# Will this change to a Trainium2 kernel pass its check?

The kernel runs 4 model parts in a row (moonenc, mixerb, ret350, qwenmoe) on the 8 cores of one Trainium2 chip. It is written with Tile and Bass and kept as a source tree under src/, which a build step joins into one file. The check builds it, runs it in the instruction-level simulator with the race detector on, and compares the outputs with a reference. The source before the change passes.

## The change

~~~diff
--- a/src/qwenmoe/norm.py
+++ b/src/qwenmoe/norm.py
@@ -3,14 +3,16 @@
 from src.common.tokens import BLOCK
 from src.qwenmoe.config import EPS, KC, ROWS, WIDTH, Y
 def emit(k):
-    nc, sq, r, mine = k.nc, k.buf("qw.sq"), k.buf("qw.r"), k.buf("qw.hTm")
+    nc, sq, r, n = k.nc, k.buf("qw.sq"), k.buf("qw.r"), KC // 2
     x = k.buf("y2T")[:, :, 0:ROWS]
     nc.vector.tensor_tensor(sq[:], x, x, op=ALU.mult)
     rms_columns(k, r[:], sq[:], 0, 6, EPS)
     pairs = lambda v: v.rearrange("p c (h a) -> p c h a", h=2)
-    spread = r[:].rearrange("p (h a) -> p h a", h=2).unsqueeze(1).to_broadcast([128, KC, 2, 16])
-    nc.vector.tensor_tensor(mine[:].rearrange("p c (a h) -> p c h a", h=2), pairs(x), spread, op=ALU.mult)
-    k.exchange.gather(k.buf("qw.hT")[:].rearrange("p r c t -> p r (c t)"), mine[:].rearrange("p c t -> p (c t)"), "R p f -> S p R f")
+    spread = r[:].rearrange("p (h a) -> p h a", h=2).unsqueeze(1).to_broadcast([128, n, 2, 16])
+    for i in range(2):
+        mine = k.buf(f"qw.hTm{i}")
+        nc.vector.tensor_tensor(mine[:].rearrange("p c (a h) -> p c h a", h=2), pairs(x[:, n * i : n * (i + 1), :]), spread, op=ALU.mult)
+        k.exchange.gather(k.buf(f"qw.hT{i}")[:].rearrange("p r c t -> p r (c t)"), mine[:].rearrange("p c t -> p (c t)"), "R p f -> S p R f")
     k.warm(18, 7)
 def residual(k):
     nc, x2 = k.nc, k.buf("qw.x2")
--- a/src/qwenmoe/plan.py
+++ b/src/qwenmoe/plan.py
@@ -17,8 +17,8 @@
         Buf("qw.mask", (128, 128), BF16, "rt.mlp", "qw.attn"),
         Buf("qw.sq", (128, KC, ROWS), BF16, "qw.norm", "qw.norm"),
         Buf("qw.r", (128, ROWS), F32, "qw.norm", "qw.norm"),
-        Buf("qw.hTm", (128, KC, ROWS), BF16, "qw.norm", "qw.qkv"),
-        Buf("qw.hT", (128, CORES, KC, ROWS), BF16, "rt.core", "qw.qkv"),
+        *(Buf(f"qw.hTm{i}", (128, KC // 2, ROWS), BF16, "qw.norm", "qw.qkv") for i in range(2)),
+        *(Buf(f"qw.hT{i}", (128, CORES, KC // 2, ROWS), BF16, "rt.core", "qw.qkv") for i in range(2)),
         Buf("qw.hV", (128, KC, TOKENS), BF16, "qw.qkv", "qw.qkv"),
         Buf("qw.x2", (ROWS, WIDTH), BF16, "qw.qkv", "qw.attn"),
         Buf("qw.xcols", (128, BLOCKS, COLS), BF16, "rt.core", "qw.out"),
--- a/src/qwenmoe/qkv.py
+++ b/src/qwenmoe/qkv.py
@@ -4,21 +4,24 @@
 from src.common.rope import turn
 from src.qwenmoe.config import COLS, HEAD, HEADS, KC, TOKENS
 def emit(k):
-    nc, hT, w = k.nc, k.buf("qw.hT"), k.buf("qw.w")
-    for j, n in ((1, "k"), (0, "q")):
-        ps = k.bank(j, (128, 2, TOKENS), F32)
-        for s in range(2):
-            for c in range(KC):
-                for h in range(HEADS):
-                    at = COLS * j + HEAD * h + 64 * s
-                    done = nc.tensor.matmul(ps[64 * h : 64 * (h + 1), s, :], lhsT=w[:, c, at : at + 64], rhs=hT[:, :, c, :], start=c == 0, stop=c == KC - 1, skip_group_check=True)
-        if j == 1:
-            k.stream.gate(done)
-        tables, bias = k.buf("qw.turns")[:, 1 - j], vectors.columns(k, "qwenmoe_b_" + n)
-        out, work = k.buf(f"qw.{n}T"), k.buf("qw.work")
+    nc, w, n = k.nc, k.buf("qw.w"), KC // 2
+    hT = [k.buf(f"qw.hT{i}") for i in range(2)]
+    banks = {j: k.bank(j, (128, 2, TOKENS), F32) for j in (1, 0)}
+    for part in range(2):
+        for j, ps in banks.items():
+            for s in range(2):
+                for c in range(n * part, n * (part + 1)):
+                    for h in range(HEADS):
+                        at = COLS * j + HEAD * h + 64 * s
+                        done = nc.tensor.matmul(ps[64 * h : 64 * (h + 1), s, :], lhsT=w[:, c, at : at + 64], rhs=hT[part][:, :, c % n, :], start=c == 0, stop=c == KC - 1, skip_group_check=True)
+    k.stream.gate(done)
+    for j, name in ((1, "k"), (0, "q")):
+        tables, bias, ps = k.buf("qw.turns")[:, 1 - j], vectors.columns(k, "qwenmoe_b_" + name), banks[j]
+        out, work = k.buf(f"qw.{name}T"), k.buf("qw.work")
         turn(nc, (out[:, 0], out[:, 1]), (ps[:, 0], ps[:, 1]), tables[:, 0], tables[:, 1], [work[:, i] for i in range(4)], [bias[:, i : i + 1] for i in range(2)])
     hV = k.buf("qw.hV")
-    nc.scalar.copy(hV[:].rearrange("p c (r t) -> p r c t", r=CORES), hT[:])
+    for part in range(2):
+        nc.scalar.copy(hV[:, n * part : n * (part + 1)].rearrange("p c (r t) -> p r c t", r=CORES), hT[part][:])
     ps, cols = k.bank(2, (128, 2, COLS), F32), slice(2 * COLS, 3 * COLS)
     for i in range(2):
         accumulate(nc, ps[:, i, :], [(hV[:, c, 128 * i : 128 * (i + 1)], w[:, c, cols]) for c in range(KC)])
--- a/src/schedule.py
+++ b/src/schedule.py
@@ -62,7 +62,7 @@
     out["mx.chan"] = [lambda: channel_mlp.emit(k)]
     out["rt.norm"] = [lambda: ret_norm.emit(k), ret_fold]
     out["rt.qkvg"] = [lambda: qkvg.emit(k), lambda: tokens_first(k, k.buf("y1")[:], k.buf("y1T")[:], 6, nc.scalar.copy)]
-    out["rt.core"] = [lambda: retention.emit(k), lambda: send(1), lambda: meet("qw.hT", "qw.xcols", "qw.mixall0", "qw.mixall1", "qw.yall", also=[every[2]], more=1)]
+    out["rt.core"] = [lambda: retention.emit(k), lambda: send(1), lambda: meet("qw.hT0", "qw.hT1", "qw.xcols", "qw.mixall0", "qw.mixall1", "qw.yall", also=[every[2]], more=1)]
     out["rt.out"] = [lambda: gate.emit(k), lambda: ret_out.emit(k)]
     out["rt.mlp"] = [ret_mlp_and_fold]
     out["qw.norm"] = [lambda: store(0, 0, 5), lambda: store(1, 0, 5), lambda: qwen_norm.emit(k)]
~~~

## Review

Nothing has been printed yet beyond the change, which splits the qw.hT gather in two and lets the query and key banks accumulate in two parts. The question here is where the tiles qw.hT and qw.hTm, the exchange and the gate are named across the source.

~~~text
$ grep -rnE 'qw\.hT|exchange|\.gate\(|qw\.w"|def meet|meet\(' src
src/qwenmoe/norm.py:6:    nc, sq, r, mine = k.nc, k.buf("qw.sq"), k.buf("qw.r"), k.buf("qw.hTm")
src/qwenmoe/norm.py:13:    k.exchange.gather(k.buf("qw.hT")[:].rearrange("p r c t -> p r (c t)"), mine[:].rearrange("p c t -> p (c t)"), "R p f -> S p R f")
src/qwenmoe/norm.py:19:    k.exchange.scatter(k.buf("qw.xcols")[:], x2[:], "R (u a) (S c) -> S (R a) u c", a=BLOCK)
src/qwenmoe/plan.py:13:        Buf("qw.w", (128, KC, 3 * COLS), BF16, FOLD, "qw.qkv"),
src/qwenmoe/plan.py:20:        Buf("qw.hTm", (128, KC, ROWS), BF16, "qw.norm", "qw.qkv"),
src/qwenmoe/plan.py:21:        Buf("qw.hT", (128, CORES, KC, ROWS), BF16, "rt.core", "qw.qkv"),
src/qwenmoe/attention.py:75:        k.exchange.gather(k.buf(f"qw.mixall{h}")[:], a.mixT[h][:], "R p t -> S p R t")
src/qwenmoe/qkv.py:7:    nc, hT, w = k.nc, k.buf("qw.hT"), k.buf("qw.w")
src/qwenmoe/qkv.py:16:            k.stream.gate(done)
src/mixerb/norm.py:19:    k.exchange.scatter(k.buf("mx.hch")[:], h16[:], "R (m a) (S c) -> S (R a) m c", a=BLOCK)
src/mixerb/channel_norm.py:12:    k.stream.gate(first)
src/mixerb/token_mix.py:25:    k.exchange.scatter(k.buf("mx.tmall")[:], tm[:], "R p S c -> S p R c")
src/schedule.py:28:    meet = lambda *names, also=(), more=0: k.exchange.meet([*(k.buf(n)[:] for n in names), *also], len(names) + len(also) + more)
src/schedule.py:35:        meet("m0.all", "m0.mix")
src/schedule.py:47:        fold(k, k.buf("qw.w"), k.buf("qw.raw"), vectors.columns(k, "qwenmoe_g_a"), 8, 8, work, alone=4)
src/schedule.py:55:    out["m0.attn"] += [lambda: meet("m1.all", "m1.mix")]
src/schedule.py:57:    out["m1.attn"] += [lambda: ret_start.fade(k), lambda: meet("mx.hch", "mx.tmall", also=[every[0]])]
src/schedule.py:60:    out["mx.tok"] = [lambda: token_mix.emit(k), lambda: send(0), lambda: meet("rt.hT0", "rt.hT1", "rt.sgall", "rt.statsall", "rt.mixall", also=[every[1]])]
src/schedule.py:65:    out["rt.core"] = [lambda: retention.emit(k), lambda: send(1), lambda: meet("qw.hT", "qw.xcols", "qw.mixall0", "qw.mixall1", "qw.yall", also=[every[2]], more=1)]
src/schedule.py:85:    k.exchange.leave()
src/ret350/norm.py:17:        k.exchange.gather(k.buf(f"rt.hT{i}")[:].rearrange(flat, a=16), mine[:].rearrange("p a c u -> p (a c u)"), "R p f -> S p R f")
src/ret350/retention.py:37:    k.exchange.scatter(k.buf("rt.statsall")[:], stats[:], "R (S a) u c -> S (u a) R c")
src/ret350/retention.py:38:    k.exchange.scatter(k.buf("rt.mixall")[:], mix[:], "R (S a) u c -> S (u a) R c")
src/ret350/qkvg.py:25:    k.exchange.scatter(k.buf("rt.sgall")[:], sg[:], "R (S a) u c -> S (u a) R c")
src/common/rank0.py:12:    cc, arrived = k.exchange.cc, k.exchange.free.pop(0)
src/common/stream.py:54:            self.tc.add_manual_dep(section, self.held_by.ins.name, info, reason="weights wait for the exchange")
src/common/exchange.py:5:    def meet(self, outs, sems):
src/common/kernel.py:2:from src.common.exchange import Exchange
src/common/kernel.py:10:        self.exchange, self.signal = Exchange(tc), Signals(tc)
src/moonenc/attention.py:76:    k.exchange.scatter(k.buf(p + "mix")[:], mine[:], "R (S a) m e -> S (m a) R e", a=BLOCK)
src/moonenc/out_proj.py:9:    k.stream.gate(strided(nc, ps, k.buf(p + "mix")[:].rearrange("t h e -> t (h e)"), k.buf("ident"), KC))
src/moonenc/qkv.py:14:    k.exchange.scatter(k.buf(p + "all")[:].rearrange("p m j e -> p m (j e)"), qkv[:].rearrange("t h j e -> t (h j e)"), "R (m a) (S f) -> S (R a) m f", a=BLOCK)
src/moonenc/heads.py:10:    k.stream.gate(nc.scalar.copy(qk[:, :, :, TURNED:HEAD], x[:, :, :, TURNED:HEAD]))
~~~

The grep showed the exchange code in src/common/exchange.py, with meet taking names plus counts at src/schedule.py line 28 and a split gather already at src/ret350/norm.py line 17. The question is how meet allots semaphores, and what gather increments and waits for.

~~~text
$ cat -n src/common/exchange.py | sed -n '1,70p'
1	from src.common.base import ALL_CORES
2	class Exchange:
3	    def __init__(self, tc):
4	        self.tc, self.block = tc, None
5	    def meet(self, outs, sems):
6	        self.leave()
7	        self.block = self.tc.collective(replica_groups=ALL_CORES, shared_outs=list(outs), sems=sems)
8	        self.cc = self.block.__enter__()
9	        self.free = list(self.cc.sems)
10	    def leave(self):
11	        if self.block is not None:
12	            self.block.__exit__(None, None, None)
13	            self.block = None
14	    def _send(self, out, src, sizes, **pattern):
15	        arrived = self.free.pop(0)
16	        inc = self.cc.remote_dma_broadcast_einops(out, src, remote_sem=arrived, sizes=sizes, **pattern)
17	        self.cc.wait_inc(arrived, inc, acquire=[out])
18	    def gather(self, out, src, pattern, **sizes):
19	        self._send(out, src, sizes, repeat=pattern)
20	    def scatter(self, out, src, pattern, **sizes):
21	        self._send(out, src, sizes, rearrange=pattern)
~~~

The exchange lines showed that each gather pops one semaphore and names that one in its wait_inc. The grep showed that src/schedule.py holds the meet calls. The question for these lines is which stages run in what order and what the meet lists contain.

~~~text
$ cat -n src/schedule.py | sed -n '1,80p'
1	from src.common import consts, rank0, vectors
2	from src.common.arena import Arena, Buf
3	from src.common.base import BF16, CORES, ENGINE
4	from src.common.fold import fold
5	from src.common.kernel import LOG_EXP, Kernel
6	from src.common.stream import Group, Stream
7	from src.common.transposes import tokens_first
8	from src.mixerb import channel_mlp, channel_norm, norm, plan as mixer_plan, start as mixer_start, token_mix
9	from src.moonenc import attention, mlp, out_proj, plan as moon_plan, qkv, start as moon_start
10	from src.qwenmoe import attention as qwen_attention, norm as qwen_norm, out_proj as qwen_out, plan as qwen_plan, qkv as qwen_qkv, start as qwen_start
11	from src.ret350 import gate, mlp as ret_mlp, norm as ret_norm, out_proj as ret_out, plan as ret_plan, qkvg, retention, start as ret_start
12	STAGES = ["setup", *moon_plan.STAGES, *mixer_plan.STAGES, *ret_plan.STAGES, *qwen_plan.STAGES, "end"]
13	SHARDS = ret_plan.SHARDS | qwen_plan.SHARDS
14	ORDERED = {ENGINE.PE, ENGINE.Activation, ENGINE.DVE, ENGINE.Pool, ENGINE.SP}
15	def all_bufs():
16	    hand = [
17	        Buf("y0", (80, 416), BF16, "mx.norm", "mx.tok"),
18	        Buf("y1T", (128, 6, 80), BF16, "mx.chan", "rt.out"),
19	        Buf("y1", (80, 768), BF16, "rt.qkvg", "rt.core"),
20	        Buf("y2T", (128, 8, 64), BF16, "rt.mlp", "qw.qkv"),
21	        Buf("y2", (64, 1024), BF16, "qw.qkv", "qw.qkv"),
22	    ]
23	    shared = consts.bufs("setup", "end") + vectors.bufs("m0.attn", "qw.attn") + hand
24	    return shared + moon_plan.bufs() + mixer_plan.bufs() + ret_plan.bufs() + qwen_plan.bufs()
25	def steps(k, ins, outs):
26	    nc = k.nc
27	    every = [nc.dram_tensor(f"y{i}all", [CORES, rows, n], BF16)[:, :, :] for i, (rows, n) in enumerate(((80, 416), (80, 768), (64, 1024)))]
28	    meet = lambda *names, also=(), more=0: k.exchange.meet([*(k.buf(n)[:] for n in names), *also], len(names) + len(also) + more)
29	    send = lambda i: rank0.send(k, every[i], k.buf(f"y{i}")[:], every[i])
30	    store = lambda i, first, blocks: rank0.store_rows(k, outs[i], every[i], first, blocks)
31	    def setup():
32	        k.table(LOG_EXP)
33	        moon_start.load_rows(k)
34	        consts.make(k)
35	        meet("m0.all", "m0.mix")
36	        moon_start.pads(k)
37	    def late_setup():
38	        vectors.make(k, 5)
39	        ret_start.tables(k)
40	        k.warm(18, 5)
41	    def ret_fold():
42	        fold(k, k.buf("rt.w"), k.buf("rt.raw"), vectors.columns(k, "ret350_g_a"), 6, 2, [k.buf("rt.fold")[:]])
43	    def ret_mlp_and_fold():
44	        ps = ret_mlp.emit(k)
45	        qwen_start.mask(k)
46	        work = [k.buf("qw.fold")[:, i] for i in range(2)]
47	        fold(k, k.buf("qw.w"), k.buf("qw.raw"), vectors.columns(k, "qwenmoe_g_a"), 8, 8, work, alone=4)
48	        ret_mlp.finish(k, ps)
49	        qwen_start.tables(k)
50	    out = {"setup": [setup]}
51	    for i in range(2):
52	        for s, f in (("qkv", qkv.emit), ("attn", attention.emit), ("out", out_proj.emit), ("mlp", mlp.emit)):
53	            out[f"m{i}.{s}"] = [lambda f=f, i=i: f(k, i)]
54	    out["m0.qkv"] += [lambda: k.warm(16, 5), lambda: moon_start.tables(k), lambda: ret_start.gaps(k), lambda: consts.make_late(k)]
55	    out["m0.attn"] += [lambda: meet("m1.all", "m1.mix")]
56	    out["m1.qkv"] += [lambda: mixer_start.load_rows(k), lambda: k.warm(16, 5)]
57	    out["m1.attn"] += [lambda: ret_start.fade(k), lambda: meet("mx.hch", "mx.tmall", also=[every[0]])]
58	    out["m1.out"] += [lambda: mixer_start.reorder(k)]
59	    out["mx.norm"] = [lambda: norm.emit(k), late_setup]
60	    out["mx.tok"] = [lambda: token_mix.emit(k), lambda: send(0), lambda: meet("rt.hT0", "rt.hT1", "rt.sgall", "rt.statsall", "rt.mixall", also=[every[1]])]
61	    out["mx.cnorm"] = [lambda: channel_norm.emit(k)]
62	    out["mx.chan"] = [lambda: channel_mlp.emit(k)]
63	    out["rt.norm"] = [lambda: ret_norm.emit(k), ret_fold]
64	    out["rt.qkvg"] = [lambda: qkvg.emit(k), lambda: tokens_first(k, k.buf("y1")[:], k.buf("y1T")[:], 6, nc.scalar.copy)]
65	    out["rt.core"] = [lambda: retention.emit(k), lambda: send(1), lambda: meet("qw.hT", "qw.xcols", "qw.mixall0", "qw.mixall1", "qw.yall", also=[every[2]], more=1)]
66	    out["rt.out"] = [lambda: gate.emit(k), lambda: ret_out.emit(k)]
67	    out["rt.mlp"] = [ret_mlp_and_fold]
68	    out["qw.norm"] = [lambda: store(0, 0, 5), lambda: store(1, 0, 5), lambda: qwen_norm.emit(k)]
69	    out["qw.qkv"] = [lambda: tokens_first(k, k.buf("y2")[:], k.buf("y2T")[:], 3, nc.scalar.copy), lambda: send(2), lambda: qwen_qkv.emit(k), lambda: qwen_norm.residual(k)]
70	    out["qw.attn"] = [lambda: store(2, 128, 4), lambda: qwen_attention.emit(k)]
71	    out["qw.out"] = [lambda: qwen_out.emit(k), lambda: qwen_out.store(k)]
72	    return out
73	def run(tc, stack, ins, outs):
74	    arena = Arena(tc, stack, all_bufs(), STAGES)
75	    groups = moon_plan.groups(ins) + [Group("m0.attn", vectors.loads(ins))] + mixer_plan.groups(ins) + ret_plan.groups(ins, qwen_plan.groups(ins))
76	    k = Kernel(tc, ins, outs, arena, Stream(tc, arena, groups))
77	    todo = steps(k, ins, outs)
78	    stack.enter_context(tc.manual_schedule(engines=ORDERED))
79	    for stage in STAGES:
80	        arena.enter(stage)
~~~

The key hazard is accumulation in one bank: the second half-row start flag now lies between two parts of the first half-row. Placement of the split tiles and the semaphore pool are open as well. The question for the pages is what start=True does to the rest of a PSUM bank.

~~~text
$ grep -rnE 'start=|start flag|accumulat|zero region|pending' docs
(library or docs, not printed)
~~~

The schedule lines import the arena from src/common/arena.py at line 2. The question is how src/common/arena.py places buffers by stage and how it allots banks.

~~~text
$ cat -n src/common/arena.py | sed -n '1,80p'
1	from dataclasses import dataclass
2	from src.common.base import PSUM, nbytes
3	SBUF_BYTES = 205 * 1024
4	BANK_BYTES = 2048
5	BANKS = 8
6	ALIGN = 64
7	@dataclass(frozen=True)
8	class Buf:
9	    name: str
10	    shape: tuple
11	    dtype: object
12	    first: str
13	    last: str
14	    @property
15	    def size(self):
16	        n = nbytes(self.dtype)
17	        for d in self.shape[1:]:
18	            n *= d
19	        return -(-n // ALIGN) * ALIGN
20	def solve(bufs, stages):
21	    at = {s: i for i, s in enumerate(stages)}
22	    placed, offsets = [], {}
23	    for b in sorted(bufs, key=lambda b: (-b.size, at[b.first])):
24	        assert b.name not in offsets and at[b.first] <= at[b.last], b
25	        taken = sorted((o, o + p.size) for o, p in placed if at[p.first] <= at[b.last] and at[b.first] <= at[p.last])
26	        offset = 0
27	        for low, high in taken:
28	            if offset + b.size <= low:
29	                break
30	            offset = max(offset, high)
31	        placed.append((offset, b))
32	        offsets[b.name] = offset
33	    return offsets, max(o + p.size for o, p in placed)
34	class Arena:
35	    def __init__(self, tc, stack, bufs, stages):
36	        self.bufs = {b.name: b for b in bufs}
37	        self.stages = stages
38	        self.offsets, self.used = solve(bufs, stages)
39	        assert self.used <= SBUF_BYTES, f"the plan needs {self.used} of {SBUF_BYTES} bytes"
40	        self.sbuf = stack.enter_context(tc.tile_pool(name="arena", bufs=1))
41	        self.psum = stack.enter_context(tc.tile_pool(name="banks", bufs=1, space=PSUM))
42	        self.stage = stages[0]
43	        self.live, self.count = {}, 0
44	    def enter(self, stage):
45	        self.stage = stage
46	    def get(self, name):
47	        b, at = self.bufs[name], self.stages.index
48	        assert at(b.first) <= at(self.stage) <= at(b.last), f"{name} used in {self.stage}, planned {b.first}..{b.last}"
49	        if name not in self.live:
50	            tag = name.replace(".", "_")
51	            self.live[name] = self.sbuf.tile(list(b.shape), b.dtype, name=tag, tag=tag, offset=self.offsets[name])
52	        return self.live[name]
53	    def bank(self, first, shape, dtype):
54	        self.count += 1
55	        tag = f"bank{first}_{self.count}"
56	        return self.psum.tile(list(shape), dtype, name=tag, tag=tag, offset=first * BANK_BYTES)
~~~

The pages point to docs/trainium-docs/memories/02-psum.md line 13 and docs/trainium-docs/engines/06-advanced-details.md line 154, the first of which has a start flag clear the written bits over a zero region, and the second gives that region on TRN2 as the 2 KiB bank of the output on the 32-partition quadrants written; qkv.py line 9 puts both halves in one tile. The question is the config sizes, especially TOKENS, KC and COLS, that place both halves in one bank.

~~~text
$ grep -rnE = src/qwenmoe/config.py
1:TOKENS, ROWS, BLOCKS = 256, 32, 2
2:WIDTH, Y = 2048, 1024
3:HEADS, HEAD = 2, 128
4:COLS = HEADS * HEAD
5:KC = 8
6:OC = 16
7:EPS, SCALE = 1e-6, 0.088388348
8:MASK = -(2.0**100)
~~~

The config gives TOKENS 256 and KC 8, so a (128, 2, 256) F32 tile is 2 x 256 x 4 = 2048 bytes, one whole bank. The pages pointed to docs/trainium-docs/memories/02-psum.md line 13 for the written bits and their zero region, cut off in the listing. The question is what that page says about interleaved groups within one bank, and what a later non-start matmul does after another start.

~~~text
$ grep -rnE 'has_written|zero region|interleav|first_mm' docs/trainium-docs/memories/02-psum.md
(library or docs, not printed)
~~~

The exchange opens tc.collective with shared outs and a count of semaphores, at exchange.py line 7. The question is which file under lib/concourse defines that block and its wait_inc.

~~~text
$ grep -rnE 'def collective|def remote_dma_broadcast_einops|def wait_inc|shared_outs' lib/concourse
(library or docs, not printed)
~~~

The grep of the PSUM page pointed to docs/trainium-docs/memories/02-psum.md lines 105 to 164. The question is what a start flag in one half does to the other half's accumulation.

~~~text
$ cat -n docs/trainium-docs/memories/02-psum.md | sed -n '105,164p'
(library or docs, not printed)
~~~

The grep pointed to lib/concourse/tile.py lines 692 to 1160 for the block's wait_inc and its broadcast. The question is how wait_inc orders the acquire and which engine waits, so that two gathers in a row can be judged for a block or a shared count.

~~~text
$ cat -n lib/concourse/tile.py | sed -n '686,765p'
(library or docs, not printed)
~~~

The tile.py lines showed that wait_inc on one of the block's own semaphores, not a kept one, and without block_collective executes nothing itself, and that later accesses of the acquired buffers wait for the arrivals. The page lines 126 and 156 say a second start in the same bank and quadrant clears the first group's bits, so its next non-start matmul overwrites the partial sum. The pages tie the clearing of the written bits to bank and quadrant on silicon, but the check runs in the simulator. The question for the next lines of docs/trainium-docs/memories/02-psum.md is whether the simulator raises or computes silently with the check skipped.

~~~text
$ cat -n docs/trainium-docs/memories/02-psum.md | sed -n '165,174p'
(library or docs, not printed)
~~~

The page has the simulator clear the bits by bank and quadrant too (line 166), and with the group check skipped it gives wrong numbers without an error message (line 173). The first grep showed a split gather already at src/ret350/norm.py line 17, and the same model part's projection in src/ret350/qkvg.py. The question is whether its loop accumulates in two parts over the split gather, and in which banks.

~~~text
$ cat -n src/ret350/qkvg.py | sed -n '1,30p'
1	from src.common.base import ACT, ALU, F32
2	from src.common.matmul import accumulate
3	from src.common.rope import turn
4	from src.ret350.config import BLOCKS, DK, HALF, TOKENS, YC
5	def emit(k):
6	    nc, w, n = k.nc, k.buf("rt.w"), YC // 2
7	    hT = lambda c: k.buf(f"rt.hT{c // n}")[:, :, c % n, :]
8	    cos, sin = k.buf("rt.turns")[:, 0, :], k.buf("rt.turns")[:, 1, :]
9	    banks = {(name, s): k.bank(2 * j + s, (128, TOKENS), F32) for j, name in enumerate("kq") for s in range(2)}
10	    for half in range(2):
11	        for (name, s), ps in banks.items():
12	            cols = slice(DK * "qk".index(name) + s, DK * ("qk".index(name) + 1), 2)
13	            accumulate(nc, ps[:], [(w[:, c, cols], hT(c)) for c in range(n * half, n * (half + 1))], first=half == 0, last=half == 1)
14	    for name in "kq":
15	        out, work = k.buf(f"rt.{name}T"), k.buf("rt.work")
16	        turn(nc, (out[:, 0], out[:, 1]), (banks[name, 0][:], banks[name, 1][:]), cos, sin, [work[:, i] for i in range(4)])
17	    v, sg, th = k.buf("rt.v"), k.buf("rt.sg"), k.buf("rt.th")
18	    for u in range(BLOCKS):
19	        ps = k.bank(4 + u, (128, 2 * HALF), F32)
20	        accumulate(nc, ps[:], [(hT(c)[:, :, u], w[:, c, 2 * DK :]) for c in range(YC)])
21	        gate = ps[:, HALF:]
22	        nc.scalar.copy(v[:, u, :], ps[:, 0:HALF])
23	        nc.scalar.activation(th[:, u % 2], gate, ACT.Tanh, scale=0.5)
24	        nc.vector.scalar_tensor_tensor(sg[:, u, :], th[:, u % 2], 1.0, gate, op0=ALU.add, op1=ALU.mult)
25	    k.exchange.scatter(k.buf("rt.sgall")[:], sg[:], "R (S a) u c -> S (u a) R c")
~~~

The rt.qkvg stage splits the same way with one bank per half, and the qwen change keeps both halves in one bank. The key and query banks remain decisive: 2 x 256 x 4 = 2048 bytes is one bank, and the page on PSUM, lines 156 and 173, gives silent wrong numbers. The limit on eight semaphores stays open.

## Verdict

1. The change splits qw.hT and qw.hTm in two, gathers twice, and accumulates c 0 to 3 for both halves s before c 4 to 7.
2. Before, src/qwenmoe/qkv.py lines 10 to 14 finished s=0 (c 0 to 7) before s=1 started, so the second start cleared bits that nothing needed.
3. Now s=1, c=0 starts between the two parts of s=0. Both halves share one bank: 2 x 256 x 4 = 2048 bytes (config.py line 1, arena.py line 4). The PSUM page, lines 156 and 166, says that start clears the bank's bits on the quadrants written, which are those of the same h. Then s=0, c=4 overwrites, so s=0 keeps c 4 to 7 only, in k and q. skip_group_check silences the check (line 169), and line 173 promises wrong numbers without an error. src/ret350/qkvg.py line 9 gives each half its own bank.
4. Arrivals: each gather pops its own semaphore and acquires its own tile (exchange.py lines 15 to 17); wait_inc on such a semaphore of the block, not a kept one, and without block_collective executes nothing itself.
5. Semaphores: meet now asks for 7 + 1 = 8; whether 8 fits the limit stays open, likely harmless.
6. Placement: arena.py line 25 separates tiles with overlapping stages; total size and the reuse of freed bytes were not computed, so that stays open.
7. Step 3 weighs most.

Forecast: wrong values.

## The check

~~~text
tile_stack_moonenc_mixerb_ret350_qwenmoe.py: 50 modules, 1433 lines
Relative error of output 0 in the simulator: 4.237e-03
Relative error of output 1 in the simulator: 5.105e-03
Relative error of output 2 in the simulator: 7.610e-03
Relative error of output 3 in the simulator: 1.601e-01
E   AssertionError: relative error 1.601088e-01 > 2e-2 in output 3
E   assert 0.16010879298880162 < 0.02
1 failed
~~~

## Finding the cause

The check answered with a comparison failure: output 3 has a relative error of 1.601e-01 against 2e-2, with outputs 0 to 2 in bounds. The question is how the changed src/qwenmoe/qkv.py stands now, line by line, with the start flag of each matmul and the bank tiles it writes.

~~~text
$ cat -n src/qwenmoe/qkv.py | sed -n '1,30p'
1	from src.common import vectors
2	from src.common.base import CORES, F32
3	from src.common.matmul import accumulate
4	from src.common.rope import turn
5	from src.qwenmoe.config import COLS, HEAD, HEADS, KC, TOKENS
6	def emit(k):
7	    nc, w, n = k.nc, k.buf("qw.w"), KC // 2
8	    hT = [k.buf(f"qw.hT{i}") for i in range(2)]
9	    banks = {j: k.bank(j, (128, 2, TOKENS), F32) for j in (1, 0)}
10	    for part in range(2):
11	        for j, ps in banks.items():
12	            for s in range(2):
13	                for c in range(n * part, n * (part + 1)):
14	                    for h in range(HEADS):
15	                        at = COLS * j + HEAD * h + 64 * s
16	                        done = nc.tensor.matmul(ps[64 * h : 64 * (h + 1), s, :], lhsT=w[:, c, at : at + 64], rhs=hT[part][:, :, c % n, :], start=c == 0, stop=c == KC - 1, skip_group_check=True)
17	    k.stream.gate(done)
18	    for j, name in ((1, "k"), (0, "q")):
19	        tables, bias, ps = k.buf("qw.turns")[:, 1 - j], vectors.columns(k, "qwenmoe_b_" + name), banks[j]
20	        out, work = k.buf(f"qw.{name}T"), k.buf("qw.work")
21	        turn(nc, (out[:, 0], out[:, 1]), (ps[:, 0], ps[:, 1]), tables[:, 0], tables[:, 1], [work[:, i] for i in range(4)], [bias[:, i : i + 1] for i in range(2)])
22	    hV = k.buf("qw.hV")
23	    for part in range(2):
24	        nc.scalar.copy(hV[:, n * part : n * (part + 1)].rearrange("p c (r t) -> p r c t", r=CORES), hT[part][:])
25	    ps, cols = k.bank(2, (128, 2, COLS), F32), slice(2 * COLS, 3 * COLS)
26	    for i in range(2):
27	        accumulate(nc, ps[:, i, :], [(hV[:, c, 128 * i : 128 * (i + 1)], w[:, c, cols]) for c in range(KC)])
28	    nc.scalar.copy(k.buf("qw.v")[:], ps[:])
~~~

The listing shows start=c == 0 at src/qwenmoe/qkv.py line 16 for both halves s, inside the loop over part, with both halves in one (128, 2, 256) F32 tile from line 9. The question for this run is whether a single start per bank and head brings output 3 back under 2e-2.

The comparison fails in output 3 (1.601e-01 against 2e-2). In src/qwenmoe/qkv.py line 9 each of the key and query tiles takes 2 x 256 x 4 = 2048 bytes, one whole bank. With the part loop of line 10 outside the s loop of line 12, the order per bank is s=0 c 0 to 3, s=1 c 0 to 3, s=0 c 4 to 7, s=1 c 4 to 7. Line 16 sets start at c == 0 for s=1 too, and that start clears the written bits of the whole bank on the quadrants of that head. The matmul for s=0, c=4 therefore overwrites the sum over c 0 to 3, and skip_group_check keeps this silent. Splitting the c loop in two, with the part loop outside the s loop, set it off.

~~~diff
--- a/src/qwenmoe/qkv.py
+++ b/src/qwenmoe/qkv.py
@@ -13,7 +13,7 @@
                 for c in range(n * part, n * (part + 1)):
                     for h in range(HEADS):
                         at = COLS * j + HEAD * h + 64 * s
-                        done = nc.tensor.matmul(ps[64 * h : 64 * (h + 1), s, :], lhsT=w[:, c, at : at + 64], rhs=hT[part][:, :, c % n, :], start=c == 0, stop=c == KC - 1, skip_group_check=True)
+                        done = nc.tensor.matmul(ps[64 * h : 64 * (h + 1), s, :], lhsT=w[:, c, at : at + 64], rhs=hT[part][:, :, c % n, :], start=s == 0 and c == 0, stop=c == KC - 1, skip_group_check=True)
     k.stream.gate(done)
     for j, name in ((1, "k"), (0, "q")):
         tables, bias, ps = k.buf("qw.turns")[:, 1 - j], vectors.columns(k, "qwenmoe_b_" + name), banks[j]
~~~

The check likely passes: the start at s=0, c=0 clears the bits of the whole bank for its head, so s=1, c=0 overwrites its clear columns, and every later matmul adds. Output 3 likely falls below 2e-2, and outputs 0 to 2 likely keep their errors.

~~~text
tile_stack_moonenc_mixerb_ret350_qwenmoe.py: 50 modules, 1433 lines
Relative error of output 0 in the simulator: 4.237e-03
Relative error of output 1 in the simulator: 5.105e-03
Relative error of output 2 in the simulator: 7.610e-03
Relative error of output 3 in the simulator: 8.335e-03
1 passed
~~~

## Why

In src/qwenmoe/qkv.py the key and query tiles, (128, 2, 256) in F32, each fill one bank. The change put a part loop outside the s loop, so the s=1 start at c=0 fell between c=3 and c=4 of s=0, in the same bank and head. By 02-psum.md, on TRN2 start=True clears the written bits, not the data, of the bank on the 32-partition quadrants written, and start=False overwrites where the bit is clear; s=0 thus lost its sum over c 0 to 3. Output 3 erred by 1.601e-01; changing only the start condition to s == 0 and c == 0 gave 8.335e-03. No run separates key from query.

Here, for one head in one bank, the s=1 start inside the unfinished s=0 sum failed; that start after the finished sum, or interleaved sums without it, held.

Read before the verdict: src/common/exchange.py:1-70, src/schedule.py:1-80, src/common/arena.py:1-80, docs/trainium-docs/memories/02-psum.md:105-164, lib/concourse/tile.py:686-765, docs/trainium-docs/memories/02-psum.md:165-174, src/ret350/qkvg.py:1-30.
